# Will this change to a Trainium2 kernel pass its check?

The kernel runs 3 model parts in a row (whispe, codegen350, persimmon) on the 8 cores of one Trainium2 chip. It is written with Tile and Bass and kept as a source tree under src/, which a build step joins into one file. The check builds it, runs it in the instruction-level simulator with the race detector on, and compares the outputs with a reference. The source before the change passes.

## The change

~~~diff
--- a/src/codegen350/tables.py
+++ b/src/codegen350/tables.py
@@ -1,10 +1,13 @@
 from src.codegen350.config import AUG0
 from src.common.kit import BF
+from src.common.stream import landed
+from src.whispe.config import load
 def widen(K):
     S, m = K.sem, K.mem
     K.pool.wait_ge(S.aug, AUG0)
-    for x, raw in enumerate((m.rcos, m.rsin)):
+    for x, (raw, name) in enumerate(((m.rcos, "rcos"), (m.rsin, "rsin"))):
         K.pool.memset(m.wide[:, x], 1.0 - x).then_inc(S.t2, 1)
+        K.pool.wait_ge(*landed(K, load(name)))
         K.pool.wait_ge(S.t2, x + 1)
         for h in range(2):
             for e in range(2):
@@ -12,9 +15,9 @@
     ins.then_inc(S.t2, 1)
 def turn(K):
     S, m = K.sem, K.mem
-    out = m.bank(7).bitcast(BF)
+    out = m.bank(5).bitcast(BF)
     K.pe.wait_ge(S.t2, 3)
-    K.pe.wait_ge(S.mq, 3)
+    K.pe.wait_ge(S.ex, 18)
     for x in range(2):
         for i in range(4):
             at = 512 * x + 128 * i
--- a/src/common/consts.py
+++ b/src/common/consts.py
@@ -44,8 +44,6 @@
         src = ins[n].rearrange("(r c) -> r c", c=256)
         load(m.vecb[at : at + src.shape[0]], src)
         at += src.shape[0]
-    for t, n in ((m.rcos, "cos"), (m.rsin, "sin")):
-        load(t[:], ins["codegen350_" + n].rearrange("(i p) f -> p i f", p=128))
     load(m.bo1[:], row(w("b_o")))
     load(m.bd12[0:1], row(w("b_down")))
     load(m.bd12[32:33], row(ins["codegen350_b_down"]))
--- a/src/schedule.py
+++ b/src/schedule.py
@@ -52,7 +52,6 @@
     qkv.project_v(K, 2)
     keep(K, 2)
     exchange.hello(K)
-    tables.widen(K)
     K.pe.wait_ge(K.sem.hevv, 4)
     qkv.first_scores(K, 1)
     K.pe.wait_ge(K.sem.qe, 9)
@@ -82,8 +81,6 @@
                 if b == 0:
                     K.pe.wait_ge(K.sem.colv, 1)
                 attention.maxima_row(K, A, b + 1, b + 1, bank=7)
-            if (b, k) == (1, 5):
-                tables.turn(K)
             if (b, k) == (2, 2):
                 oproj.turn(K, 0)
             if (b, k) == (2, 3):
@@ -95,12 +92,14 @@
         if b == 0:
             exchange.wait_hello(K)
         oproj.deal_mix(K, b)
+    tables.widen(K)
 def whispe_ffn(K):
     quadnorm.combine(K, 0)
     oproj.finish(K, 0)
     oproj.turn(K, 1)
     quadnorm.turn(K, 0, 0)
     oproj.project(K, 1)
+    tables.turn(K)
     quadnorm.combine(K, 1)
     oproj.finish(K, 1)
     K.pe.wait_ge(K.sem.tq4, 2)
@@ -249,16 +248,15 @@
     for n in range(4):
         for T in range(2):
             ffn3.down_first(K, n, T)
-            if n and T:
-                out3.add(K, n - 1)
-                if n < 3:
-                    out3.send(K, n - 1)
             if n >= 2 and T:
-                out3.landed_on(K, K.dve, n - 2)
+                out3.add(K, n - 2)
+                out3.send(K, n - 2)
+            if n == 3 and T:
+                out3.landed_on(K, K.dve, 0)
             ffn3.down(K, n, T)
-    out3.send(K, 2)
-    out3.add(K, 3)
-    out3.send(K, 3)
+    for n in (2, 3):
+        out3.add(K, n)
+        out3.send(K, n)
 def landed_rows(K, eng, folds, got):
     for f in folds:
         eng.wait_ge(K.sem.r_y[f], SHARED)
@@ -268,6 +266,7 @@
     K.pool.wait_ge(S.sent, 23 * SENT)
     K.pool.wait_ge(S.sent_p0, 6 * SENT)
     K.pool.wait_ge(S.sent_p1, 4 * SENT)
+    out3.landed_on(K, K.dve, 1)
     out3.landed_on(K, K.dve, 2)
     out3.landed_on(K, K.act, 3)
     K.pool.nop().then_inc(S.fin, 1)
@@ -277,6 +276,7 @@
     stream.stream(K, first.load("wo0"), loads1.loads(K))
     stream.stream(K, second.load("wq"), loads2.loads(K))
     stream.stream(K, third.load("wu0"), loads3.loads(K))
+    K.sp.wait_ge(*quadnorm.arrived(K, 5))
     landed_rows(K, K.sp, (0, 1), K.sem.got0)
 def layers(K):
     S, m = K.sem, K.mem
--- a/src/whispe/config.py
+++ b/src/whispe/config.py
@@ -2,7 +2,7 @@
 NAME = "whispe_"
 BLOCKS, TILES, CHUNKS = 3, 6, 8
 HEADS = Attention(keys=768, causal=False, piece0={0: 0, 1: 6, 2: 12}, score_banks=(0, 2), mix_bank=6)
-LOADS = "x0 x1 wq x2 x3 wk wv x4 x5 wo0 wo1 wo2 wo3 xq0 xq1 xq2 xq3 wu0 wu1 wd0 wd1".split()
+LOADS = "x0 x1 wq x2 x3 wk wv x4 x5 wo0 wo1 wo2 wo3 xq0 xq1 xq2 xq3 wu0 wu1 wd0 wd1 rcos rsin".split()
 def load(name):
     return LOADS.index(name)
 
--- a/src/whispe/ffn.py
+++ b/src/whispe/ffn.py
@@ -21,6 +21,7 @@
     S = K.sem
     K.pe.wait_ge(S.ge, 4 * b + 2)
     if b == 0:
+        K.pe.wait_ge(S.colv, 2)
         K.pe.wait_ge(*landed(K, load("wd0")))
     for n, T in PIECES:
         ffn.down(K, b, n, T, terms(K, b)[:2], stop=False)
--- a/src/whispe/loads.py
+++ b/src/whispe/loads.py
@@ -16,5 +16,6 @@
         *[(m.xq[rows_of(j)], mine[:, :, quarter(j)]) for j in range(4)],
         *[(chunked(m.wu1[:])[:, j : j + 2], wu[:, j : j + 2]) for j in (0, 2)],
         *[(m.wd1[:, k : k + 2], wd[:, k : k + 2]) for k in (0, 2)],
+        *[(t[:], K.ins["codegen350_" + n].rearrange("(i p) f -> p i f", p=128)) for t, n in ((m.rcos, "cos"), (m.rsin, "sin"))],
     ]
 
--- a/src/whispe/oproj.py
+++ b/src/whispe/oproj.py
@@ -13,7 +13,7 @@
     S, m = K.sem, K.mem
     out = quadnorm.chain_bank(K, b).bitcast(BF)[:, 640:896]
     if b == 0:
-        K.pe.wait_ge(S.colv, 2)
+        K.pe.wait_ge(S.mq, 3)
     elif b == 1:
         K.pe.wait_ge(S.mix, 3)
     else:
~~~

## Review

The diff moves tables.widen and tables.turn, swaps bank 7 for bank 5, and reorders out3.send in src/schedule.py. Which calls on the engines stand around the old and new places of widen and turn, and which attention calls stand ahead of them?

~~~text
$ cat -n src/schedule.py | sed -n '36,115p'
36	    norm_in.gain(K, 0)
37	    for i in (2, 3):
38	        norm_in.normalize(K, i)
39	        norm_in.turn(K, i)
40	    stats(K, 2)
41	    qkv.project(K, 0)
42	    norm_in.gain(K, 1)
43	    keep(K, 0)
44	    for i in (4, 5):
45	        norm_in.normalize(K, i)
46	        norm_in.turn(K, i)
47	    qkv.project(K, 1)
48	    norm_in.gain(K, 2)
49	    keep(K, 1)
50	    qkv.project_qk(K, 2)
51	    qkv.first_scores(K, 0)
52	    qkv.project_v(K, 2)
53	    keep(K, 2)
54	    exchange.hello(K)
55	    tables.widen(K)
56	    K.pe.wait_ge(K.sem.hevv, 4)
57	    qkv.first_scores(K, 1)
58	    K.pe.wait_ge(K.sem.qe, 9)
59	    consts.warm(K, 12, 0)
60	    attention.maxima_row(K, A, 0, 0)
61	    attention.score_half(K, A, 1, 1, 0)
62	    vectors.later_vectors(K)
63	    K.pe.wait_ge(K.sem.aug, 12)
64	def stats(K, b):
65	    for i in (2 * b, 2 * b + 1):
66	        norm_in.stats(K, i)
67	def keep(K, b):
68	    for x in range(3):
69	        qkv.keep(K, b, x)
70	def whispe_rounds(K):
71	    A = first.HEADS
72	    ahead = {(0, 1): (1, 1), (0, 4): (2, 0), (1, 1): (2, 1)}
73	    for b in range(3):
74	        for k in range(6):
75	            attention.piece(K, A, b, b, k)
76	            if k >= 2:
77	                attention.values(K, A, b, b, k - 2)
78	            if (b, k) in ahead:
79	                r, T = ahead[b, k]
80	                attention.score_half(K, A, r, r, T)
81	            if (b, k) in ((0, 5), (1, 3)):
82	                if b == 0:
83	                    K.pe.wait_ge(K.sem.colv, 1)
84	                attention.maxima_row(K, A, b + 1, b + 1, bank=7)
85	            if (b, k) == (1, 5):
86	                tables.turn(K)
87	            if (b, k) == (2, 2):
88	                oproj.turn(K, 0)
89	            if (b, k) == (2, 3):
90	                oproj.project(K, 0)
91	        attention.values(K, A, b, b, 4)
92	        if b == 2:
93	            vectors.quad_tables(K)
94	        attention.values(K, A, b, b, 5)
95	        if b == 0:
96	            exchange.wait_hello(K)
97	        oproj.deal_mix(K, b)
98	def whispe_ffn(K):
99	    quadnorm.combine(K, 0)
100	    oproj.finish(K, 0)
101	    oproj.turn(K, 1)
102	    quadnorm.turn(K, 0, 0)
103	    oproj.project(K, 1)
104	    quadnorm.combine(K, 1)
105	    oproj.finish(K, 1)
106	    K.pe.wait_ge(K.sem.tq4, 2)
107	    consts.warm(K, 30, 0)
108	    for m in range(4):
109	        ffn1.up(K, 0, m)
110	        if m == 1:
111	            quadnorm.turn(K, 1, 1)
112	            oproj.turn(K, 2)
113	        if m == 2:
114	            oproj.project(K, 2)
115	    ffn1.down_first(K, 0)
~~~

The lines showed widen at line 55 after exchange.hello, and turn at line 86, before oproj.turn(K, 0) at line 88; the diff moves widen behind the rounds and turn behind oproj.project(K, 1). Where in src are the semaphores ex, mq, colv and t2 and the tiles rcos, rsin and wide incremented, awaited or placed?

~~~text
$ grep -rnE 'S\.(ex|mq|colv|t2)\b|sem\.(ex|mq|colv|t2)\b|rcos|rsin|wide\b' src
src/schedule.py:83:                    K.pe.wait_ge(K.sem.colv, 1)
src/common/arena.py:40:    ("cos", [128, 512], BF), ("sin", [128, 512], BF), ("rcos", [128, 4, 16], BF), ("rsin", [128, 4, 16], BF),
src/common/arena.py:51:E0, _ = lay(E["pe"][2], ("wide", [128, 2, 4, 128], BF))
src/common/consts.py:47:    for t, n in ((m.rcos, "cos"), (m.rsin, "sin")):
src/common/vectors.py:18:    K.dve.tensor_copy(out=m.colb[:], in_=out[:, 0:128].rearrange("p (v r) -> p v r", v=4)[:, :, 0:24]).then_inc(S.colv, 1)
src/common/attention.py:42:        K.pe.wait_ge(S.ex, n - 1)
src/common/attention.py:47:    K.act.copy(out=m.qa[64:65, :, block(b)], in_=out.rearrange("o (h q) -> o h q", h=2)).then_inc(S.mq, 1)
src/common/attention.py:52:        K.pe.wait_ge(S.mq, r + 1)
src/common/attention.py:54:        K.pe.wait_ge(S.ex, n - 1)
src/common/attention.py:67:    K.act.activation(out=m.pT[:, n % 4, :, f:256], in_=both[:, :, f:256], func=ACT.Exp, scale=SCALE).then_inc(S.ex, 1)
src/common/attention.py:71:    K.pe.wait_ge(S.ex, n + 1)
src/whispe/ffn.py:11:            K.act.wait_ge(K.sem.colv, 1)
src/whispe/oproj.py:16:        K.pe.wait_ge(S.colv, 2)
src/persimmon/fuse.py:26:    K.pe.wait_ge(S.mq, 5)
src/codegen350/tables.py:6:    for x, raw in enumerate((m.rcos, m.rsin)):
src/codegen350/tables.py:7:        K.pool.memset(m.wide[:, x], 1.0 - x).then_inc(S.t2, 1)
src/codegen350/tables.py:8:        K.pool.wait_ge(S.t2, x + 1)
src/codegen350/tables.py:11:                ins = K.pool.tensor_copy(out=m.wide[:, x, :, 64 * h + e : 64 * h + 32 : 2], in_=raw[:])
src/codegen350/tables.py:12:    ins.then_inc(S.t2, 1)
src/codegen350/tables.py:16:    K.pe.wait_ge(S.t2, 3)
src/codegen350/tables.py:17:    K.pe.wait_ge(S.mq, 3)
src/codegen350/tables.py:21:            ins = K.pe.transpose(out[:, at : at + 128], m.wide[:, x, i, :], m.ident[:])
src/codegen350/tables.py:26:    ins.then_inc(S.colv, 1)
src/codegen350/ffn.py:46:        K.pe.wait_ge(S.ex, 24)
src/codegen350/qkv.py:26:        K.act.wait_ge(S.t2, T0 + 2)
src/codegen350/qkv.py:36:        K.pool.wait_ge(S.colv, 2)
src/codegen350/qkv.py:37:        K.dve.wait_ge(S.colv, 2)
src/codegen350/qkv.py:46:        K.pool.tensor_tensor(out=m.turn_2[:, x, :], in0=m.turn_q[:, x, :], in1=m.cos[:, block(b)], op=ALU.mult).then_inc(S.t2, 1)
src/codegen350/qkv.py:50:        K.dve.wait_ge(S.t2, T0 + n + 1)
src/codegen350/qkv.py:52:    K.pool.wait_ge(S.t2, T0 + 2 * b + 2)
~~~

The list shows that wide lies at E["pe"][2] in src/common/arena.py line 51, and colv has increments in src/common/vectors.py line 18 and src/codegen350/tables.py line 26. Which other tiles lie over the bytes of wide, rcos and rsin, and which tiles start there later?

~~~text
$ cat -n src/common/arena.py | sed -n '1,80p'
1	from math import prod
2	from concourse import mybir
3	from src.common.kit import BF, F32
4	BASE, TOP = 16512, 229344
5	def lay(at, *rows):
6	    plan = {}
7	    for name, shape, dtype in rows:
8	        plan[name] = (shape, dtype, at)
9	        at += (prod(shape[1:]) * (4 if dtype == F32 else 2) + 31) // 32 * 32
10	    return plan, at
11	A, END_A = lay(
12	    BASE,
13	    ("x", [128, 6, 1024], BF), ("h1", [128, 8, 768], BF),
14	    ("wq1", [128, 8, 128], BF), ("wk1", [128, 8, 128], BF), ("wv1", [128, 8, 128], BF),
15	    ("bv1", [1, 128], BF), ("bo1", [1, 1024], BF),
16	)
17	A2, _ = lay(BASE, ("tmp3", [128, 2, 1024], BF))
18	A3, END_A3 = lay(BASE, ("wd3", [128, 8, 2048], BF))
19	B, END_B = lay(END_A, ("wo1", [128, 8, 1024], BF), ("wu1", [128, 8, 512], BF), ("wd1", [128, 4, 1024], BF))
20	B2, END_B2 = lay(
21	    END_A,
22	    ("w3", [128, 8, 1024], BF),
23	    ("turn_q", [128, 2, 256], BF), ("turn_1", [128, 2, 256], F32), ("turn_2", [128, 2, 256], F32), ("turn_v", [128, 256], BF),
24	    ("relu3", [128, 4, 256], F32), ("bd3", [1, 2048], BF), ("brow", [128, 1024], BF),
25	)
26	C, END_C = lay(
27	    END_B,
28	    ("wq2", [128, 8, 128], BF), ("wk2", [128, 8, 128], BF), ("wv2", [128, 8, 128], BF),
29	    ("wo2", [128, 1024], BF), ("wu2", [128, 8, 512], BF), ("wd2", [128, 4, 1024], BF),
30	)
31	D, END_D = lay(END_C, ("wu3", [128, 16, 1024], BF))
32	E, END_E = lay(
33	    END_D,
34	    ("ident", [128, 128], BF), ("ones", [128, 128], BF), ("sel", [128, 2, 32], BF),
35	    ("quad", [128, 4, 32], F32), ("mask_qk", [128, 128], BF), ("mask_kq", [128, 128], BF),
36	    ("swap", [128, 128], BF), ("s16", [128, 16], F32), ("s32", [128, 32], F32), ("half", [128, 1], F32),
37	    ("veca", [9, 256], BF), ("vecb", [24, 256], BF), ("cola", [128, 4, 9], F32), ("colb", [128, 4, 24], F32),
38	    ("bd12", [33, 1024], BF),
39	    ("vecq", [128, 256], BF), ("spread", [128, 128], BF), ("tableq", [128, 4, 256], BF),
40	    ("cos", [128, 512], BF), ("sin", [128, 512], BF), ("rcos", [128, 4, 16], BF), ("rsin", [128, 4, 16], BF),
41	    ("stat1", [128, 6, 2, 6], F32), ("mv1", [128, 6, 2], F32), ("rstd1", [128, 6], F32),
42	    ("qn", [128, 768], BF), ("kn", [128, 768], BF), ("qa", [128, 2, 768], BF), ("ka", [128, 2, 768], BF), ("v", [128, 6, 2, 65], BF),
43	    ("mcol", [128, 2, 4], BF), ("mpart", [128, 2, 2], BF), ("pT", [128, 4, 2, 256], BF), ("rsum", [128, 4], F32),
44	    ("mix", [128, 5, 2, 128], BF), ("mixT", [128, 2, 256], BF), ("mixg", [32, 3, 8, 128], BF), ("mixgT", [128, 2, 8, 32], BF), ("xq", [128, 3, 256], BF), ("z", [128, 3, 256], F32),
45	    ("stat", [128, 6, 6], F32), ("mv", [128, 6, 2], F32), ("var", [128, 6], F32), ("rstd", [128, 6], F32),
46	    ("cent", [128, 2, 256], F32), ("hq", [128, 2, 256], BF), ("hT", [128, 6, 256], BF),
47	    ("every", [128, 3, 8, 256], BF), ("hid", [128, 2, 4, 256], BF), ("part", [128, 2, 2, 1024], BF), ("pe", [128, 3, 2, 1024], BF),
48	    ("y", [128, 5, 256], BF), ("y3", [128, 4, 128], BF),
49	)
50	E1, _ = lay(E["mixg"][2], ("bcol", [128, 16, 32], BF), ("bup3", [128, 8], F32))
51	E0, _ = lay(E["pe"][2], ("wide", [128, 2, 4, 128], BF))
52	PRELUDE = ("s16", "s32", "veca")
53	assert A3["wd3"][2] + 6 * 4096 <= A["wq1"][2]
54	assert END_A3 <= END_A and END_B2 <= END_B and END_E <= TOP, (END_A3 - END_A, END_B2 - END_B, END_E - TOP)
55	class Arena:
56	    def __init__(self, nc, stack):
57	        stack.enter_context(nc.sbuf_tensor("arena", [128, TOP - BASE], mybir.dt.uint8))
58	        self.psum = stack.enter_context(nc.psum_tensor("banks", [128, 8 * 512], F32))
59	        self.placed = []
60	        for plan in (A, A2, A3, B, B2, C, D, E, E0, E1):
61	            for name, (shape, dtype, at) in plan.items():
62	                t = nc.alloc_sbuf_tensor_at(name, shape, dtype, offset=at)
63	                setattr(self, name, t)
64	                if name not in PRELUDE:
65	                    self.placed.append(t)
66	    def bank(self, i, n=1):
67	        return self.psum[:, 512 * i : 512 * (i + n)]
~~~

Line 51 lays wide over the first 2048 bytes of pe, which are pe[:, 0, 0] by the shape on line 47; no other row of that list starts at E["pe"][2]. Hazard one is an early write of pe. Which engines write and read wide and cos in the rest of src/codegen350/tables.py, and who increments colv there?

~~~text
$ cat -n src/codegen350/tables.py | sed -n '1,27p'
1	from src.codegen350.config import AUG0
2	from src.common.kit import BF
3	def widen(K):
4	    S, m = K.sem, K.mem
5	    K.pool.wait_ge(S.aug, AUG0)
6	    for x, raw in enumerate((m.rcos, m.rsin)):
7	        K.pool.memset(m.wide[:, x], 1.0 - x).then_inc(S.t2, 1)
8	        K.pool.wait_ge(S.t2, x + 1)
9	        for h in range(2):
10	            for e in range(2):
11	                ins = K.pool.tensor_copy(out=m.wide[:, x, :, 64 * h + e : 64 * h + 32 : 2], in_=raw[:])
12	    ins.then_inc(S.t2, 1)
13	def turn(K):
14	    S, m = K.sem, K.mem
15	    out = m.bank(7).bitcast(BF)
16	    K.pe.wait_ge(S.t2, 3)
17	    K.pe.wait_ge(S.mq, 3)
18	    for x in range(2):
19	        for i in range(4):
20	            at = 512 * x + 128 * i
21	            ins = K.pe.transpose(out[:, at : at + 128], m.wide[:, x, i, :], m.ident[:])
22	    ins.then_inc(S.tab, 1)
23	    K.dve.wait_ge(S.tab, 1)
24	    for x, table in enumerate((m.cos, m.sin)):
25	        ins = K.dve.tensor_copy(out=table[:], in_=out[:, 512 * x : 512 * x + 512])
26	    ins.then_inc(S.colv, 1)
~~~

In arena.py line 47 pe and part are placed. Where in src are the tiles pe and part and the banks of PSUM written or awaited?

~~~text
$ grep -rnE 'm\.pe\b|m\.part\b|bank\(|_bank\b|_banks' src
src/common/arena.py:66:    def bank(self, i, n=1):
src/common/consts.py:54:    out = K.mem.bank(7).bitcast(BF)
src/common/consts.py:61:        K.pe.matmul(K.mem.bank(bank)[:, 0:128], lhsT=K.mem.ident[:], rhs=K.mem.ident[:], start=True, stop=True)
src/common/vectors.py:6:        K.pe.matmul(m.bank(a)[:, 0:256], lhsT=m.spread[rows_of(a)][0:4], rhs=m.vecq[rows_of(a)][0:4], start=True, stop=True).then_inc(S.tp4, 1)
src/common/vectors.py:9:        K.act.copy(out=m.tableq[:, a : a + 2, :], in_=m.bank(a, 2).rearrange("p (a c) -> p a c", a=2)[:, :, 0:256]).then_inc(S.tq4, 1)
src/common/vectors.py:12:    out = m.bank(7).bitcast(BF)
src/common/fold.py:4:    S, m, out = K.sem, K.mem, K.mem.bank(6)[:, 0:256]
src/common/fold.py:14:                t = K.pe.matmul(out[rows_of(j)], lhsT=m.sel[:, T, :], rhs=m.pe[:, slot, T, quarter(j)], start=False, stop=T == 1)
src/common/fold.py:19:    K.dve.tensor_tensor(out=m.y[:, f, :], in0=m.bank(6)[:, 0:256], in1=residual, op=ALU.add).then_inc(S.yq, 1)
src/common/quadnorm.py:4:def chain_bank(K, q):
src/common/quadnorm.py:5:    return K.mem.bank(7 if q in (0, 2) else 6)
src/common/quadnorm.py:16:    K.pe.matmul(chain_bank(K, q)[:, 256:258], lhsT=m.quad[:].rearrange("k j t -> k (j t)"), rhs=m.mv[:, q, :], start=True, stop=True).then_inc(S.cmo, 1)
src/common/quadnorm.py:19:    mom = chain_bank(K, q)[:, 256:258]
src/common/quadnorm.py:39:    out = chain_bank(K, q).bitcast(BF)[:, 640:896]
src/common/attention.py:9:    score_banks: tuple
src/common/attention.py:10:    mix_bank: int
src/common/attention.py:16:    S, m, banks = K.sem, K.mem, banks or A.score_banks
src/common/attention.py:19:    out = [m.bank(banks[h], 2 if A.keys > 512 else 1) for h in range(2)]
src/common/attention.py:39:    out = m.bank(4 + n % 2 if bank is None else bank).bitcast(BF)[64:65, 0:512]
src/common/attention.py:50:    bank = m.bank(4 + n % 2)
src/common/attention.py:70:    bank = m.bank(A.mix_bank)
src/common/attention.py:87:    rows = m.bank(A.mix_bank)[:, 0:260].rearrange("q (g c) -> q g c", g=4)
src/common/ffn.py:4:    return K.mem.bank(t % 4 // 2)[:, 256 * (t % 2) : 256 * (t % 2) + 256]
src/common/ffn.py:22:            K.mem.bank(2 + d % 4), lhsT=l[:, 128 * T : 128 * T + 128], rhs=r[:, 512 * n : 512 * n + 512],
src/common/ffn.py:33:    (K.act.copy if T == 0 else K.dve.tensor_copy)(out=dst, in_=K.mem.bank(2 + d % 4)).then_inc((S.ea, S.ev)[T], 1)
src/whispe/config.py:4:HEADS = Attention(keys=768, causal=False, piece0={0: 0, 1: 6, 2: 12}, score_banks=(0, 2), mix_bank=6)
src/whispe/norm_in.py:23:    return K.mem.bank(2 * (b % 2), 2).bitcast(BF).rearrange("p (c t) -> p c t", c=8)
src/whispe/ffn.py:35:    ffn.keep(K, b, n, T, mem.part[:, b % 2, T, 512 * n : 512 * n + 512], sent)
src/whispe/ffn.py:38:    ffn.deal(K, b, n, mem.pe[:, b, :, half], mem.part[:, b % 2, :, half], S.r_p[b][n], (S.sent_p0, S.sent_p1)[b % 2])
src/whispe/qkv.py:6:    return K.mem.bank(4 + b % 2)
src/whispe/qkv.py:8:    return K.mem.bank(6 + b % 2)[:, 0:256]
src/whispe/qkv.py:62:                m.bank(FIRST_BANKS[T][h])[:, 0 : k1 - k0], lhsT=m.qn[heads(h), 128 * T : 128 * T + 128], rhs=m.kn[heads(h), k0:k1], start=True, stop=True
src/whispe/oproj.py:14:    out = quadnorm.chain_bank(K, b).bitcast(BF)[:, 640:896]
src/whispe/oproj.py:28:    S, m, out = K.sem, K.mem, quadnorm.chain_bank(K, b)[:, 0:256]
src/persimmon/fuse.py:33:                    m.bank(n)[32 * g : 32 * g + 32], lhsT=m.bcol[:, c, :], rhs=m.wu3[:, c, 512 * n : 512 * n + 512], start=s == 0, stop=s == 3
src/persimmon/fuse.py:38:        K.act.copy(out=m.brow[:, 512 * n : 512 * n + 512], in_=m.bank(n)).then_inc(S.be, 1)
src/persimmon/fuse.py:40:    S, m, out = K.sem, K.mem, K.mem.bank(7)[:, 0:8]
src/persimmon/ffn.py:44:    part = mem.part[:].rearrange("p T a c -> p T (a c)")
src/persimmon/ffn.py:53:    return K.mem.pe[:, 1:3].rearrange("q s T c -> q (s T c)").rearrange("q (n T c) -> q n T c", n=4, T=2)[:, n]
src/persimmon/out.py:8:    S, m, out = K.sem, K.mem, K.mem.bank(6 + n % 2)[:, 0:128]
(51 lines in all)
~~~

tables.py showed PE transposing wide at line 21, DVE copying to cos and sin and incrementing colv at line 26, and whispe/ffn.py line 38 deals part to pe[:, b], likely on other cores. Hazard one thus may cross cores; hazard two is bank 5 sharing, three the t2 counts, four out3 order. What does PE run between whispe's line 106 and the first down?

~~~text
$ cat -n src/schedule.py | sed -n '106,168p'
106	    K.pe.wait_ge(K.sem.tq4, 2)
107	    consts.warm(K, 30, 0)
108	    for m in range(4):
109	        ffn1.up(K, 0, m)
110	        if m == 1:
111	            quadnorm.turn(K, 1, 1)
112	            oproj.turn(K, 2)
113	        if m == 2:
114	            oproj.project(K, 2)
115	    ffn1.down_first(K, 0)
116	    quadnorm.combine(K, 2)
117	    oproj.finish(K, 2)
118	    pieces1(K, 0)
119	    deal1(K, 0)
120	    for m in range(4):
121	        ffn1.up(K, 1, m)
122	        if m == 0:
123	            quadnorm.turn(K, 2, 2)
124	        if m % 2:
125	            fuse.chunk(K, m // 2)
126	    ffn1.down_first(K, 1)
127	    fuse.chunk(K, 2)
128	    pieces1(K, 1)
129	    deal1(K, 1)
130	    out1.add(K, 0)
131	    norm2.read(K, 0)
132	    fuse.columns(K)
133	    for m in range(4):
134	        ffn1.up(K, 2, m)
135	        if m == 1:
136	            quadnorm.combine(K, 3)
137	            norm2.finish(K, 0)
138	            fuse.chunk(K, 3)
139	    quadnorm.turn(K, 3, 0)
140	    fuse.chunk(K, 4)
141	    ffn1.down_first(K, 2)
142	    out1.add(K, 1)
143	    norm2.read(K, 1)
144	    pieces1(K, 2)
145	    quadnorm.combine(K, 4)
146	    norm2.finish(K, 1)
147	def pieces1(K, b):
148	    for n, T in ffn1.PIECES:
149	        ffn1.down(K, b, n, T)
150	def deal1(K, b):
151	    for n in range(2):
152	        ffn1.deal(K, b, n)
153	def codegen(K):
154	    A = second.HEADS
155	    qkv2.project(K, 0, range(2))
156	    quadnorm.turn(K, 4, 1)
157	    qkv2.project(K, 0, range(2, 3))
158	    qkv2.take(K, 0)
159	    qkv2.rotate(K, 0)
160	    qkv2.turn_values(K, 0)
161	    ffn2.up(K, 0, 0)
162	    ffn2.gelu(K, 0, 0)
163	    for c in (5, 6, 7):
164	        fuse.chunk(K, c)
165	    K.pool.wait_ge(*quadnorm.arrived(K, 4))
166	    deal1(K, 2)
167	    K.pe.wait_ge(K.sem.rq, 2)
168	    K.pe.wait_ge(K.sem.ve, 1)
~~~

Lines 109-121 showed deal1(K, 0) standing before ffn1.up(K, 1, m); oproj.turn(K, 2) and quadnorm.turn(K, 1, 1) stand before it in the listing. Since whispe/ffn.py line 38 calls ffn.deal with pe and r_p, does src/common/ffn.py send part to another core, on which engine, and after which waits?

~~~text
$ cat -n src/common/ffn.py | sed -n '1,60p'
1	from src.common.exchange import deal_rows
2	from src.common.kit import ACT, halves_first
3	def slot_of(K, t):
4	    return K.mem.bank(t % 4 // 2)[:, 256 * (t % 2) : 256 * (t % 2) + 256]
5	def up(K, t, m, weight, chunks, rhs):
6	    S = K.sem
7	    if t >= 4 and t % 2 == 0:
8	        K.pe.wait_ge(S.ge, t - 2)
9	    for c in range(chunks):
10	        ins = K.pe.matmul(slot_of(K, t), lhsT=weight[:, c, 128 * m : 128 * m + 128], rhs=rhs(c), start=c == 0, stop=c == chunks - 1)
11	    ins.then_inc(S.up, 1)
12	def gelu(K, t, bias, hid):
13	    K.act.wait_ge(K.sem.up, t + 2 - t % 2)
14	    K.act.activation(out=halves_first(hid), in_=slot_of(K, t), func=ACT.Gelu_apprx_tanh, bias=bias).then_inc(K.sem.ge, 1)
15	def down(K, i, n, T, terms, start=True, stop=True):
16	    S, d = K.sem, 4 * i + 2 * n + T
17	    e = d // 2
18	    if e >= 2 and start:
19	        K.pe.wait_ge((S.ea, S.ev)[T], e - 1)
20	    for k, (l, r) in enumerate(terms):
21	        ins = K.pe.matmul(
22	            K.mem.bank(2 + d % 4), lhsT=l[:, 128 * T : 128 * T + 128], rhs=r[:, 512 * n : 512 * n + 512],
23	            start=start and k == 0, stop=stop and k == len(terms) - 1,
24	        )
25	    if stop:
26	        ins.then_inc(S.dn, 1)
27	def keep(K, i, n, T, dst, sent=()):
28	    S, d = K.sem, 4 * i + 2 * n + T
29	    eng = (K.act, K.dve)[T]
30	    for gate in sent:
31	        eng.wait_ge(*gate)
32	    eng.wait_ge(S.dn, d + 1)
33	    (K.act.copy if T == 0 else K.dve.tensor_copy)(out=dst, in_=K.mem.bank(2 + d % 4)).then_inc((S.ea, S.ev)[T], 1)
34	def deal(K, i, n, dst, src, arrival, sent):
35	    S, e = K.sem, 2 * i + n
36	    K.pool.wait_ge(S.ea, e + 1)
37	    K.pool.wait_ge(S.ev, e + 1)
38	    deal_rows(K, dst, src, arrival, sent)
~~~

The answer is yes in outline: deal at lines 34-38 waits on Pool for ea and ev, both counts of the own core, then calls deal_rows; down at line 22 puts d = 3 in bank 5. Nothing there names a peer's progress. Does deal_rows in src/common/exchange.py go straight to other cores, with any handshake from the receiver, and what does hello establish?

~~~text
$ cat -n src/common/exchange.py | sed -n '1,50p'
1	from src.common.kit import CORES
2	HERE, SHARED, SENT = 16, 32, 16
3	def hello(K):
4	    K.pool.remote_sem_update_broadcast(K.sem.hello, K.sem.sent, bir_kernel_barrier=CORES)
5	def wait_hello(K):
6	    K.pool.wait_ge(K.sem.hello, HERE)
7	def _send(K, dst, src, arrival, sent, **pattern):
8	    K.pool.remote_dma_broadcast_einops(dst, src, remote_sem=arrival, local_sem=sent, **pattern)
9	def gather(K, dst, src, arrival):
10	    _send(K, dst, src, arrival, K.sem.sent, repeat="R p f -> S p R f")
11	def deal_tokens(K, dst, src, arrival):
12	    _send(K, dst, src, arrival, K.sem.sent, rearrange="R (S p) T c -> S (T p) R c")
13	def deal_rows(K, dst, src, arrival, sent):
14	    _send(K, dst, src, arrival, sent, rearrange="R (S p) T f -> S (R p) T f")
15	def place_rows(K, dst, src, arrival):
16	    _send(K, dst, src, arrival, K.sem.sent, repeat="R (j t) c -> S (R t) (j c)", sizes={"j": 4})
~~~

deal_rows at lines 13-14 issues a remote DMA broadcast with an arrival count, and those lines show no permission from the receiver; hello at lines 3-6 is one early barrier. So a peer's pe[:, 0] write could meet this core's PE read of wide. Which peer arrivals do up, down and keep in src/whispe/ffn.py await before deal of block 0?

~~~text
$ cat -n src/whispe/ffn.py | sed -n '1,40p'
1	from src.common import ffn, quadnorm
2	from src.common.stream import landed
3	from src.whispe.config import CHUNKS, load
4	PIECES = ((0, 0), (0, 1), (1, 0), (1, 1))
5	def up(K, b, m):
6	    if m == 0:
7	        K.pe.wait_ge(*quadnorm.arrived(K, b))
8	        if b == 0:
9	            K.pe.wait_ge(*landed(K, load("wu0")))
10	            K.pe.wait_ge(*landed(K, load("wu1")))
11	            K.act.wait_ge(K.sem.colv, 1)
12	    ffn.up(K, 4 * b + m, m, K.mem.wu1, CHUNKS, lambda c: quadnorm.gathered(K, b, c))
13	    if m % 2:
14	        if (b, m) == (2, 1):
15	            K.act.wait_ge(K.sem.dn, 4)
16	        for t in (m - 1, m):
17	            ffn.gelu(K, 4 * b + t, K.mem.colb[:, 2 + t % 2, t // 2 : t // 2 + 1], K.mem.hid[:, b % 2, t, :])
18	def terms(K, b):
19	    return [(K.mem.hid[:, b % 2, k, :], K.mem.wd1[:, k, :]) for k in range(4)]
20	def down_first(K, b):
21	    S = K.sem
22	    K.pe.wait_ge(S.ge, 4 * b + 2)
23	    if b == 0:
24	        K.pe.wait_ge(*landed(K, load("wd0")))
25	    for n, T in PIECES:
26	        ffn.down(K, b, n, T, terms(K, b)[:2], stop=False)
27	def down(K, b, n, T):
28	    S, mem = K.sem, K.mem
29	    if (n, T) == (0, 0):
30	        K.pe.wait_ge(S.ge, 4 * b + 4)
31	        if b == 0:
32	            K.pe.wait_ge(*landed(K, load("wd1")))
33	    ffn.down(K, b, n, T, terms(K, b)[2:], start=False)
34	    sent = [(S.sent_p0, 32)] if b == 2 and n == 0 else []
35	    ffn.keep(K, b, n, T, mem.part[:, b % 2, T, 512 * n : 512 * n + 512], sent)
36	def deal(K, b, n):
37	    S, mem, half = K.sem, K.mem, slice(512 * n, 512 * n + 512)
38	    ffn.deal(K, b, n, mem.pe[:, b, :, half], mem.part[:, b % 2, :, half], S.r_p[b][n], (S.sent_p0, S.sent_p1)[b % 2])
~~~

up awaits arrived(K, 0) and the loads, down_first and down await ge, wd0 and wd1, and deal awaits nothing from peers in those lines; the new colv wait is local. In src/common/quadnorm.py, what does a core finish before it sends block 0, and which engine sends it?

~~~text
$ cat -n src/common/quadnorm.py | sed -n '1,65p'
1	from src.common.exchange import HERE, gather
2	from src.common.kit import ALU, BF, EPS
3	DV0 = 12
4	def chain_bank(K, q):
5	    return K.mem.bank(7 if q in (0, 2) else 6)
6	def read(K, q, src):
7	    S, st, mv = K.sem, K.mem.stat[:, q, :], K.mem.mv[:, q, :]
8	    K.dve.bn_stats(out=st, in_=src).then_inc(S.dv, 1)
9	    K.dve.wait_ge(S.dv, DV0 + 4 * q + 1)
10	    K.dve.bn_aggr(out=mv, in_=st).then_inc(S.dv, 1)
11	    K.dve.wait_ge(S.dv, DV0 + 4 * q + 2)
12	    K.dve.scalar_tensor_tensor(out=mv[:, 1:2], in0=mv[:, 0:1], scalar=mv[:, 0:1], in1=mv[:, 1:2], op0=ALU.mult, op1=ALU.add).then_inc(S.cmb, 1)
13	def combine(K, q):
14	    S, m = K.sem, K.mem
15	    K.pe.wait_ge(S.cmb, q + 1)
16	    K.pe.matmul(chain_bank(K, q)[:, 256:258], lhsT=m.quad[:].rearrange("k j t -> k (j t)"), rhs=m.mv[:, q, :], start=True, stop=True).then_inc(S.cmo, 1)
17	def finish(K, q, src, gain=None, bias=None):
18	    S, m = K.sem, K.mem
19	    mom = chain_bank(K, q)[:, 256:258]
20	    cent, out, var, rstd = m.cent[:, q % 2, :], m.hq[:, q % 2, :], m.var[:, q : q + 1], m.rstd[:, q : q + 1]
21	    K.dve.wait_ge(S.cmo, q + 1)
22	    K.dve.tensor_scalar(out=var, in0=mom[:, 0:1], scalar1=mom[:, 0:1], scalar2=mom[:, 1:2], op0=ALU.mult, op1=ALU.subtract).then_inc(S.dv, 1)
23	    K.dve.wait_ge(S.dv, DV0 + 4 * q + 3)
24	    K.dve.tensor_scalar(out=var, in0=var, scalar1=-1.0, scalar2=EPS, op0=ALU.mult, op1=ALU.add).then_inc(S.vr, 1)
25	    K.pool.wait_ge(S.vr, q + 1)
26	    K.pool.tensor_tensor(out=rstd, in0=var, in1=m.half[:], op=ALU.pow).then_inc(S.pw, 1)
27	    if gain is not None:
28	        K.dve.scalar_tensor_tensor(out=cent, in0=src, scalar=mom[:, 0:1], in1=gain, op0=ALU.subtract, op1=ALU.mult).then_inc(S.dv, 1)
29	        K.dve.wait_ge(S.dv, DV0 + 4 * q + 4)
30	    K.dve.wait_ge(S.pw, q + 1)
31	    if q >= 2:
32	        K.dve.wait_ge(S.tq, q - 1)
33	    if gain is not None:
34	        K.dve.scalar_tensor_tensor(out=out, in0=cent, scalar=rstd, in1=bias, op0=ALU.mult, op1=ALU.add).then_inc(S.hq, 1)
35	    else:
36	        K.dve.tensor_scalar(out=out, in0=src, scalar1=mom[:, 0:1], scalar2=rstd, op0=ALU.subtract, op1=ALU.mult).then_inc(S.hq, 1)
37	def turn(K, q, slot):
38	    S, m = K.sem, K.mem
39	    out = chain_bank(K, q).bitcast(BF)[:, 640:896]
40	    K.pe.wait_ge(S.hq, q + 1)
41	    for u in range(2):
42	        t = K.pe.transpose(out[:, 128 * u : 128 * u + 128], m.hq[:, q % 2, u:256:2], m.ident[:])
43	    t.then_inc(S.tq, 1)
44	    K.act.wait_ge(S.tq, q + 1)
45	    K.act.copy(out=m.hT[:, q, :], in_=out).then_inc(S.hs, 1)
46	    K.pool.wait_ge(S.hs, q + 1)
47	    gather(K, m.every[:, slot], m.hT[:, q, :], S.r_h[q])
48	def gathered(K, slot, c):
49	    j, u = divmod(c, 2)
50	    at = 32 * (4 * u + j)
51	    return K.mem.every[:, slot, :, at : at + 32]
52	def arrived(K, q):
53	    return K.sem.r_h[q], HERE
~~~

In schedule.py lines 88-114 oproj.turn and oproj.project stand on PE around the moved tables.turn, and line 97 has deal_mix. Which peer arrivals does src/whispe/oproj.py await for blocks 0 to 2, and could one of them come from a peer after its tables.turn?

~~~text
$ cat -n src/whispe/oproj.py | sed -n '1,50p'
1	from src.common import quadnorm
2	from src.common.attention import mix
3	from src.common.exchange import HERE, deal_tokens
4	from src.common.kit import ALU, BF, quarter, rows_of
5	from src.common.stream import landed
6	from src.whispe.config import HEADS, load
7	def deal_mix(K, b):
8	    S, m = K.sem, K.mem
9	    mix(K, HEADS, b, b)
10	    K.pool.wait_ge(S.mix, b + 1)
11	    deal_tokens(K, m.mixg[:, b], m.mix[:, b], S.r_mix[b])
12	def turn(K, b):
13	    S, m = K.sem, K.mem
14	    out = quadnorm.chain_bank(K, b).bitcast(BF)[:, 640:896]
15	    if b == 0:
16	        K.pe.wait_ge(S.colv, 2)
17	    elif b == 1:
18	        K.pe.wait_ge(S.mix, 3)
19	    else:
20	        K.pe.wait_ge(S.hs, 1)
21	    K.pe.wait_ge(S.r_mix[b], HERE)
22	    for s in range(8):
23	        ins = K.pe.transpose(out[:, 32 * s : 32 * s + 32], m.mixg[:, b, s, :], m.ident[0:32, 0:32])
24	    ins.then_inc(S.mt, 1)
25	    K.dve.wait_ge(S.mt, b + 1)
26	    K.dve.tensor_copy(out=m.mixgT[:, b % 2], in_=out.rearrange("p (s t) -> p s t", s=8)).then_inc(S.mg, 1)
27	def project(K, b):
28	    S, m, out = K.sem, K.mem, quadnorm.chain_bank(K, b)[:, 0:256]
29	    if b == 0:
30	        for j in range(4):
31	            K.dve.wait_ge(*landed(K, load(f"xq{j}")))
32	    K.pe.wait_ge(S.mg, b + 1)
33	    for j in range(4):
34	        K.pe.matmul(out[rows_of(j)], lhsT=m.ones[0:1, 0:32], rhs=m.bo1[0:1, quarter(j)], start=True, stop=False)
35	    for s in range(8):
36	        if b == 0 and s % 2 == 0:
37	            K.pe.wait_ge(*landed(K, load(f"wo{s // 2}")))
38	        for j in range(4):
39	            ins = K.pe.matmul(out[rows_of(j)], lhsT=m.mixgT[:, b % 2, s, :], rhs=m.wo1[:, s, quarter(j)], start=False, stop=s == 7)
40	    ins.then_inc(S.zp, 1)
41	    K.dve.wait_ge(S.zp, b + 1)
42	    K.dve.tensor_tensor(out=m.z[:, b, :], in0=out, in1=m.xq[:, b, :], op=ALU.add).then_inc(S.zc, 1)
43	    K.dve.wait_ge(S.zc, b + 1)
44	    quadnorm.read(K, b, m.z[:, b, :])
45	def finish(K, b):
46	    m = K.mem
47	    if b == 0:
48	        K.dve.wait_ge(K.sem.tq4, 2)
49	    quadnorm.finish(K, b, m.z[:, b, :], m.tableq[:, 0, :], m.tableq[:, 1, :])
~~~

Block 0 is gathered at quadnorm.py line 47 after PE line 43; schedule.py line 102 precedes the moved tables.turn, so arrival 0 does not cover it. oproj.turn awaits r_mix at line 21, dealt by a peer in whispe_rounds. Does any other wait on a peer's arrival, anywhere in src, stand before deal1(K, 0), and how are load indices based?

~~~text
$ grep -rnE 'arrived\(|r_mix|r_h\b|r_p\b|r_y\b|sem\.hello|LOADS|got0|def landed' src
src/schedule.py:165:    K.pool.wait_ge(*quadnorm.arrived(K, 4))
src/schedule.py:206:    K.pool.wait_ge(K.sem.r_p[3][1], exchange.HERE)
src/schedule.py:247:    landed_rows(K, K.pool, (2,), K.sem.got0b)
src/schedule.py:262:def landed_rows(K, eng, folds, got):
src/schedule.py:264:        eng.wait_ge(K.sem.r_y[f], SHARED)
src/schedule.py:280:    landed_rows(K, K.sp, (0, 1), K.sem.got0)
src/schedule.py:284:    done = {(S.got0, 1): [K.y0[:, :]], (S.got0b, 1): [K.y0b[:, :]], (S.got1, 1): [K.y1[:, :]], **{(S.got2[n], 1): [K.y2[n][:, :]] for n in range(4)}, (S.fin, 2): [*(t[:] for t in m.placed), m.psum[:]]}
src/common/stream.py:12:def landed(K, k):
src/common/fold.py:11:        K.pe.wait_ge(S.r_p[f][n], HERE)
src/common/fold.py:22:    place_rows(K, dst, K.mem.y[:, f, :], K.sem.r_y[f])
src/common/quadnorm.py:47:    gather(K, m.every[:, slot], m.hT[:, q, :], S.r_h[q])
src/common/quadnorm.py:52:def arrived(K, q):
src/common/quadnorm.py:53:    return K.sem.r_h[q], HERE
src/common/exchange.py:4:    K.pool.remote_sem_update_broadcast(K.sem.hello, K.sem.sent, bir_kernel_barrier=CORES)
src/common/exchange.py:6:    K.pool.wait_ge(K.sem.hello, HERE)
src/common/sems.py:14:    sent sent_p0 sent_p1 got0 got0b got1 got20 got21 got22 got23 fin
src/common/sems.py:18:    r_mix0 r_mix1 r_mix2
src/common/sems.py:33:        self.r_mix = [getattr(self, f"r_mix{b}") for b in range(3)]
src/common/sems.py:34:        self.r_h = [getattr(self, f"r_h{q}") for q in range(6)]
src/common/sems.py:35:        self.r_p = [[getattr(self, f"r_p{f}{n}") for n in range(2)] for f in range(5)]
src/common/sems.py:37:        self.r_y = [getattr(self, f"r_y{f}") for f in range(5)]
src/whispe/config.py:5:LOADS = "x0 x1 wq x2 x3 wk wv x4 x5 wo0 wo1 wo2 wo3 xq0 xq1 xq2 xq3 wu0 wu1 wd0 wd1".split()
src/whispe/config.py:7:    return LOADS.index(name)
src/whispe/ffn.py:7:        K.pe.wait_ge(*quadnorm.arrived(K, b))
src/whispe/ffn.py:38:    ffn.deal(K, b, n, mem.pe[:, b, :, half], mem.part[:, b % 2, :, half], S.r_p[b][n], (S.sent_p0, S.sent_p1)[b % 2])
src/whispe/oproj.py:11:    deal_tokens(K, m.mixg[:, b], m.mix[:, b], S.r_mix[b])
src/whispe/oproj.py:21:    K.pe.wait_ge(S.r_mix[b], HERE)
src/persimmon/config.py:1:from src.codegen350.config import LOADS as SECOND
src/persimmon/config.py:2:from src.whispe.config import LOADS as FIRST
src/persimmon/config.py:7:LOADS = [*(f"wu{c + 8 * f}" for c in range(8) for f in range(2)), *(f"wd{k}{n}" for k in range(8) for n in range(2)), "bd"]
src/persimmon/config.py:9:    return len(FIRST) + len(SECOND) + LOADS.index(name)
src/persimmon/ffn.py:11:        K.pe.wait_ge(*quadnorm.arrived(K, 5))
src/persimmon/loads.py:4:BEHIND = (("r_mix0", 3), ("r_mix1", 3), ("r_h4", 16))
src/persimmon/out.py:30:def landed_on(K, eng, n):
src/codegen350/config.py:2:from src.whispe.config import LOADS as BEFORE
src/codegen350/config.py:7:LOADS = "wq wk wv wo wu0 wu1 wu2 wu3 wd0 wd1 wd2 wd3".split()
src/codegen350/config.py:11:    return len(BEFORE) + LOADS.index(name)
src/codegen350/ffn.py:53:    ffn.deal(K, i, n, mem.pe[:, b, :, half], mem.part[:, b, :, half], S.r_p[i][n], (S.sent_p0, S.sent_p1)[b])
src/codegen350/qkv.py:8:    K.pe.wait_ge(*quadnorm.arrived(K, 3 + b))
~~~

In whispe_rounds and whispe_ffn, the printed lines show hello, r_mix in oproj.turn and arrived(K, 0) in up as the peer arrivals awaited ahead of deal1(K, 0); load bases use len, so they shift together. The peer overwrite of wide stays unguarded. Does the check on the changed kernel report the remote write of pe against the PE read of wide?

## Verdict

1. The change moves tables.widen behind the rounds and tables.turn behind oproj.project(K, 1), uses bank 5, and reorders loads and out3.
2. arena.py line 51 lays wide (2*4*128*2 = 2048 bytes) over pe[:, 0, 0] (1024*2 = 2048 bytes). deal (ffn.py lines 34-38, whispe/ffn.py line 38) lets every core write pe[:, 0] on its peers.
3. Before: turn stood at (1, 5) on PE, ahead of the block 2 mix. A peer needed r_mix[2] in oproj.turn(K, 2) before deal1(K, 0), so the reads of wide were ordered.
4. Now: a core can send its block 2 mix (schedule.py line 97) and gather block 0 (line 102) before its PE runs tables.turn. In whispe_rounds and whispe_ffn, the printed lines show hello, r_mix and arrived(K, 0) awaited from peers ahead of line 119; block 1 is awaited at line 121. The added colv wait is on the core's own count and says nothing of a peer's progress. A peer's deal and this core's transposes at tables.py line 21 are unordered.
5. Pool's writes of wide precede its block 0 pow (quadnorm.py line 26), and its block 0 gather awaits hs, which follows that pow through the waits on pw, hq and tq: closed.
6. Bank 5: the own down_first (d = 3) follows colv 2, after DVE's copies: closed on that side. The lines of attention.py behind ex 18 were not read: open, likely sound.
7. Load bases use len(BEFORE) and len(FIRST): indices shift together. A queue cycle at rcos, the codegen t2 counts (T0) and out3's order were not read: open, weighed lower.
8. The risk of step 4 weighs most and comes out as a data race.

Forecast: data race.

## The check

~~~text
tile_stack_whispe_codegen350_persimmon.py: 33 modules, 1409 lines
E   concourse.bass_interp.WorkerRaceCondition: Worker process crashed during simulation: 1 (exit code 1), 2 (exit code 1), 3 (exit code 1), 4 (exit code 1), 5 (exit code 1), 6 (exit code 1), 7 (exit code 1), 8 (exit code 1)
E   Worker 1 raised bass_rust.RaceCondition: Multi-core race on timed_kernel/pe_171: prior op issued by core 0, current op issued by core 1 (detected on core 0)
E   WRITE(timed_kernel/pe_171) without proper synchronization with prior op READ(timed_kernel/wide_174) which is core 0 PE instruction #488, but this WRITE is only synchronized with core 0 PE instructions through #451.
E   Prior Instruction I-1263 :  PE Matmult wait:S[ex]>=18 out=[dt.bfloat16@banks_set+5120:[[8192, 128], [1, 128]]] in=[dt.bfloat16@timed_kernel/ident_121_set:[[128, 128], [1, 128]], dt.bfloat16@timed_kernel/wide_174_set:[[1024, 128], [1, 128]]] start_tensor_calc=True stop_tensor_calc=True is_transpose=True tile_size=(128, 128) tile_position=(0, 0)  layer=timed_kernel
E   Current Instruction I-1469 :  PL RemoteDMABroadcastHostgenTriggerAnt wait:S[ev]>=1 out=[dt.bfloat16@timed_kernel/pe_171_set:[[6144, 128], [1024, 2], [1, 512]]] in=[dt.bfloat16@timed_kernel/part_170_set:[[4096, 128], [1024, 2], [1, 512]]] contiguous_bytes=1024 remote_sem=192 remote_sem_name=r_p00 local_sem_update=SyncUpdate(sync_type='semaphore', id=172, ant_name='sent_p0', update_mode='sem-add-imm', update_value=16, update_reg=None) src_stride_d=4194304 src_stride_i=262144 src_stride_j=2048 dst_stride_s=4194304 dst_stride_i=262144 dst_stride_j=2048 dim_i=16 dim_j=2 dst_shared=False cce=0 cce_dtype=0 replica_group_size=8 port_peer_only=False  layer=timed_kernel
E   Prior READ AP: PhysicalAccessPattern(ap=[[1024, 128], [1, 128]], offset=0, dtype=dt.bfloat16, dynamic_ap_info=None, memref='timed_kernel/wide_174', memsetref='timed_kernel/wide_174_set', shape_register=None, bass_ap=None)
E   Current WRITE AP: PhysicalAccessPattern(ap=[[6144, 16], [1024, 2], [1, 512]], offset=98304, dtype=dt.bfloat16, dynamic_ap_info=None, memref='timed_kernel/pe_171', memsetref='timed_kernel/pe_171_set', shape_register=None, bass_ap=None)
E   Shadow view of prior READ:743
E   Shadow view of current WRITE:899
E   Prior Instruction Traceback:
E     File "test_sim_stack_whispe_codegen350_persimmon.py", line 1161, in test_tile_stack_whispe_codegen350_persimmon
E       _rtest()
E     File "test_sim_stack_whispe_codegen350_persimmon.py", line 867, in test_tile_stack_whispe_codegen350_persimmon
E       _ret = tile_stack_whispe_codegen350_persimmon_kernel(tc, ins, outs)
E     File "src/main.py:24, in tile_stack_whispe_codegen350_persimmon_kernel
E       schedule__layers(K)
E     File "src/schedule.py:289, in schedule__layers
E       schedule__whispe_ffn(K)
E     File "src/schedule.py:102, in schedule__whispe_ffn
E       codegen350_tables__turn(K)
E     File "src/codegen350/tables.py:24, in codegen350_tables__turn
E       ins = K.pe.transpose(out[:, at : at + 128], m.wide[:, x, i, :], m.ident[:])
E   Current Instruction Traceback:
E     File "test_sim_stack_whispe_codegen350_persimmon.py", line 1161, in test_tile_stack_whispe_codegen350_persimmon
E       _rtest()
E     File "test_sim_stack_whispe_codegen350_persimmon.py", line 867, in test_tile_stack_whispe_codegen350_persimmon
E       _ret = tile_stack_whispe_codegen350_persimmon_kernel(tc, ins, outs)
E     File "src/main.py:24, in tile_stack_whispe_codegen350_persimmon_kernel
E       schedule__layers(K)
E     File "src/schedule.py:289, in schedule__layers
E       schedule__whispe_ffn(K)
E     File "src/schedule.py:118, in schedule__whispe_ffn
E       schedule__deal1(K, 0)
E     File "src/schedule.py:151, in schedule__deal1
E       whispe_ffn__deal(K, b, n)
E     File "src/whispe/ffn.py:39, in whispe_ffn__deal
E       common_ffn__deal(K, b, n, mem.pe[:, b, :, half], mem.part[:, b % 2, :, half], S.r_p[b][n], (S.sent_p0, S.sent_p1)[b % 2])
E     File "src/common/ffn.py:38, in common_ffn__deal
E       common_exchange__deal_rows(K, dst, src, arrival, sent)
E     File "src/common/exchange.py:14, in common_exchange__deal_rows
...
E       K.pool.remote_dma_broadcast_einops(dst, src, remote_sem=arrival, local_sem=sent, **pattern)
E     File "concourse/bass.py", line 830, in remote_dma_broadcast_einops
E   (The other workers' errors are in this exception's `raised`, and on stderr.)
1 failed
~~~

## Finding the cause

The check answered yes: it named core 1's write of pe against core 0's PE read of wide, at deal1(K, 0). Lines 119-129 of src/schedule.py put up(K, 1) between deal1(K, 0) and deal1(K, 1), and up awaits arrived(K, 1). Does the check pass when wide lies over slot 1 of pe instead of slot 0?

The message names core 1's remote broadcast into pe, with arrival r_p00, against core 0's PE transpose reading wide. src/common/arena.py line 51 lays wide over pe[:, 0, 0]. The diff moved tables.turn in src/schedule.py behind oproj.project(K, 1), so a core can send its block 2 mix and gather block 0 before it reads wide; these are the latest arrivals a peer awaits before deal1(K, 0). The added colv wait is on the core's own count and says nothing of a peer's progress. Slot 1 is written by deal1(K, 1), after down of block 1, hence after up(K, 1) awaited arrived(K, 1). Each peer gathers block 1 at the end of quadnorm.turn(K, 1, 1), whose PE transposes follow tables.turn. One slot is 2*1024*2 = 4096 bytes.

~~~diff
--- a/src/common/arena.py
+++ b/src/common/arena.py
@@ -48,7 +48,7 @@
     ("y", [128, 5, 256], BF), ("y3", [128, 4, 128], BF),
 )
 E1, _ = lay(E["mixg"][2], ("bcol", [128, 16, 32], BF), ("bup3", [128, 8], F32))
-E0, _ = lay(E["pe"][2], ("wide", [128, 2, 4, 128], BF))
+E0, _ = lay(E["pe"][2] + 4096, ("wide", [128, 2, 4, 128], BF))
 PRELUDE = ("s16", "s32", "veca")
 assert A3["wd3"][2] + 6 * 4096 <= A["wq1"][2]
 assert END_A3 <= END_A and END_B2 <= END_B and END_E <= TOP, (END_A3 - END_A, END_B2 - END_B, END_E - TOP)
~~~

The race between the write of pe and the read of wide should be gone, because the block 1 arrival orders each peer's deal1(K, 1) behind tables.turn. The check likely passes; the parts of the change in the out3 order and in bank 5 that were not read are the remaining risk.

~~~text
tile_stack_whispe_codegen350_persimmon.py: 33 modules, 1409 lines
Relative error of output 0 in the simulator: 3.332e-03
Relative error of output 1 in the simulator: 4.742e-03
Relative error of output 2 in the simulator: 5.692e-03
1 passed
~~~

## Why

In src/common/arena.py wide lay over the first 2048 bytes of pe, in slot 0, into which deal1(K, 0) broadcasts on other cores. The change put tables.turn behind quadnorm.turn(K, 0, 0), so the r_mix and arrived(K, 0) that peers awaited ahead of that broadcast no longer covered the PE read of wide. The first run reported a RaceCondition: core 1's write of pe against core 0's read of wide. The sole edit moved wide by 4096 bytes into slot 1, which deal1(K, 1) writes after up awaited arrived(K, 1), gathered behind tables.turn; that run passed.

In these runs, sharing bytes with a remotely written slot held where the writing core had awaited an arrival that each receiving core sent after its own read, and failed where the awaited arrivals could precede that read.

Read before the verdict: src/schedule.py:36-115, src/common/arena.py:1-80, src/codegen350/tables.py:1-27, src/schedule.py:106-168, src/common/ffn.py:1-60, src/common/exchange.py:1-50, src/whispe/ffn.py:1-40, src/common/quadnorm.py:1-65, src/whispe/oproj.py:1-50.
